# Will this change to a Trainium2 kernel pass its check?

The kernel runs 3 model parts in a row (whispd, granmoe, helium) on the 8 cores of one Trainium2 chip. It is written with Tile and Bass and kept as a source tree under src/, which a build step joins into one file. The check builds it, runs it in the instruction-level simulator with the race detector on, and compares the outputs with a reference. The source before the change passes.

## The change

~~~diff
--- a/src/common/exchange.py
+++ b/src/common/exchange.py
@@ -1,27 +1,33 @@
+from contextlib import contextmanager
 from concourse import bass, mybir
 from concourse.replica_groups import get_hbm_peer
 from src.common.dt import GROUP
-def broadcast(k, dst, src, stream=None, **pattern):
-    with k.tc.collective(replica_groups=GROUP, shared_outs=[dst], sems=1, stream=stream) as cc:
-        inc = cc.remote_dma_broadcast_einops(dst, src, remote_sem=cc.sems[0], **pattern)
-        cc.wait_inc(cc.sems[0], inc, acquire=[dst])
-def all_gather(k, dst, src, pattern, stream=None):
-    broadcast(k, dst, src, stream, repeat=pattern)
-def all_to_all(k, dst, src, pattern, stream=None):
-    broadcast(k, dst, src, stream, rearrange=pattern)
-def to_pair(k, stream, sends):
-    dsts = [dst for dst, _, _ in sends]
-    with k.tc.collective(replica_groups=GROUP, shared_outs=dsts, sems=1, stream=stream) as cc:
-        sem = cc.sems[0]
-        for arm in k.tc.SwitchCoreId([mybir.EngineType.Pool], n=128):
+class Exchange:
+    def __init__(self, cc, dsts):
+        self.cc, self.dsts = cc, dsts
+    def broadcast(self, src, hold=False, **pattern):
+        [dst] = self.dsts
+        inc = self.cc.remote_dma_broadcast_einops(dst, src, remote_sem=self.cc.sems[0], **pattern)
+        self.cc.wait_inc(self.cc.sems[0], inc, acquire=[dst], block_collective=hold)
+    def gather(self, src, pattern, hold=False):
+        self.broadcast(src, hold, repeat=pattern)
+    def scatter(self, src, pattern, hold=False):
+        self.broadcast(src, hold, rearrange=pattern)
+    def to_pair(self, tc, srcs, engines):
+        sem = self.cc.sems[0]
+        for arm in tc.SwitchCoreId([mybir.EngineType.Pool], n=128):
             peer = get_hbm_peer(arm.pa)
-            cc.remote_dma_fused([
+            self.cc.remote_dma_fused([
                 bass.RemoteDMATransfer(
-                    dma_engine_mask=engines & peer.peer_dma_mask,
+                    dma_engine_mask=mask & peer.peer_dma_mask,
                     srcs=[src],
                     dsts=[bass.Dst(dst, rid=peer.peer_routing_id, pnc=peer.peer_pid, write_sem=sem.sem)],
                 )
-                for dst, src, engines in sends
+                for dst, src, mask in zip(self.dsts, srcs, engines, strict=True)
             ])
-        cc.wait_inc(sem, sum(e.bit_count() for _, _, e in sends), acquire=dsts)
+        self.cc.wait_inc(sem, sum(e.bit_count() for e in engines), acquire=self.dsts)
+@contextmanager
+def opened(k, *dsts, stream=None):
+    with k.tc.collective(replica_groups=GROUP, shared_outs=list(dsts), sems=1, stream=stream) as cc:
+        yield Exchange(cc, list(dsts))
 
--- a/src/common/stream.py
+++ b/src/common/stream.py
@@ -5,10 +5,6 @@
     buf: str
     src: object
     part: object = slice(None)
-def pieces(buf, src, width=256):
-    for at in range(0, src.shape[2], width):
-        cols = slice(at, at + width)
-        yield Load(buf, src[:, :, cols], (slice(None), slice(None), cols))
 class Gate(NamedTuple):
     mark: str
 class Stream:
--- a/src/common/transpose.py
+++ b/src/common/transpose.py
@@ -1,5 +1,5 @@
-def blocks(k, out, x, which, rows):
-    x = x[:rows, :].rearrange("t (p c) -> t c p", p=128)
+def blocks(k, out, x, which, rows, major="p"):
+    x = x[:rows, :].rearrange("t (p c) -> t c p" if major == "p" else "t (c p) -> t c p", p=128)
     for i, c in enumerate(which):
         k.nc.tensor.transpose(out[:, i, :rows], x[:, c, :], k["ident"][:rows, :rows])
 
--- a/src/granmoe/loads.py
+++ b/src/granmoe/loads.py
@@ -1,4 +1,4 @@
-from src.common.stream import Gate, Load, pieces
+from src.common.stream import Gate, Load
 def loads(k, parts):
     names = {"g": "gate", "u": "up", "d": "down"}
     for part in parts.split():
@@ -6,7 +6,7 @@
             yield Gate(part[1:-1])
             continue
         src = k.ins[f"granmoe_w_{names[part[0]]}"][int(part[1]), :, :].rearrange("(k p) f -> p k f", p=128)
-        yield from pieces("w" + part, src)
+        yield Load("w" + part, src)
 def gates(k):
     yield Load("gates", k.ins["granmoe_gates"][:, :])
 
--- a/src/granmoe/plan.py
+++ b/src/granmoe/plan.py
@@ -16,7 +16,7 @@
     *[Buf(f"ehT{i}", (128, FT, T), BF16, "g_exp", "g_exp") for i in range(2)],
     Buf("yb", (T, D), BF16, "g_exp", "g_mix"),
     Buf("y5", (128, DT, 24), BF16, "g_mix", "g_mix"),
-    Buf("rx5", (128, 8, DT * 24), BF16, "g_exp", "h_in"),
+    Buf("rx5", (128, 8, DT * 24), BF16, "w_sum", "h_in"),
     Buf("rx6", (128, D), BF16, "g_exp", "h_mix"),
     Buf("sel16", (T, ROWS), BF16, "w_in", "g_mix"),
     Buf("sum16", (128, ROWS), BF16, "w_in", "h_mix"),
--- a/src/granmoe/result.py
+++ b/src/granmoe/result.py
@@ -1,15 +1,10 @@
 from src.common.dt import ALU, F32
-from src.common.exchange import all_gather, all_to_all
 from src.granmoe.config import DT, MIX, ROWS
-def hand_over(k, tokens, bank):
-    n = 24
-    ps = k.banks.tile(bank, (128, DT, n), F32, "y5_ps")
+def tokens(k, which, bank):
+    ps = k.banks.tile(bank, (128, DT, 24), F32, "y5_ps")
     for c in range(DT):
-        k.nc.tensor.matmul(ps[:, c, :], k["yb"][:, c * 128:(c + 1) * 128], k["ident"][:, tokens], start=True, stop=True)
+        k.nc.tensor.matmul(ps[:, c, :], k["yb"][:, c * 128:(c + 1) * 128], k["ident"][:, which], start=True, stop=True)
     k.nc.vector.tensor_copy(k["y5"][:], ps[:])
-    all_gather(k, k["rx5"][:], k["y5"][:].rearrange("p c t -> p (c t)"), "R p n -> S p R n")
-def scatter(k):
-    all_to_all(k, k["rx6"][:], k["yb"][:], "R (S t) d -> S (R t) d", "side")
 def rows(k, bank):
     for n in range(2):
         cols = slice(n * 512, (n + 1) * 512)
@@ -18,7 +13,6 @@
         for lo, hi in ((0, 512),) if n == 0 else ((512, 768), (768, 1024)):
             x = k["x16"][:, lo % 768:lo % 768 + hi - lo]
             k.nc.vector.scalar_tensor_tensor(k["y16"][:, lo:hi], ps[:, lo - 512 * n:hi - 512 * n], MIX, x, ALU.mult, ALU.add)
-def gather(k):
-    all_gather(k, k["rx7"][:], k["y16"][:], "R t d -> S (R t) d", "side")
+def store(k):
     k.nc.sync.dma_start(out=k.outs[1][:, :], in_=k["rx7"][:])
 
--- a/src/helium/out.py
+++ b/src/helium/out.py
@@ -1,6 +1,5 @@
 from concourse import bass
 from src.common.dt import ALU, F32
-from src.common.exchange import all_gather
 from src.common.gemm import chain
 from src.helium.config import B, D, DT, E, G, OUT
 def run(k):
@@ -11,6 +10,6 @@
     first = k.ids.dve % 4 * OUT
     x = k["hxn"][:].rearrange("b c f -> b (c f)")[:, bass.ds(first, OUT)]
     nc.vector.tensor_tensor(k["hy"][:], y[:], x, ALU.add)
-    all_gather(k, k["rx9"][:], k["hy"][:], "R b c -> S b R c")
-    nc.sync.dma_start(out=k.outs[2][:, :], in_=k["rx9"][:].rearrange("b r c -> b (r c)"))
+def store(k):
+    k.nc.sync.dma_start(out=k.outs[2][:, :], in_=k["rx9"][:].rearrange("b r c -> b (r c)"))
 
--- a/src/schedule.py
+++ b/src/schedule.py
@@ -2,7 +2,8 @@
 from src.common import consts, ids, norms, stream, vectors, warm
 from src.common.background import Background
 from src.common.dt import ACT
-from src.common.exchange import all_gather
+from src.common.exchange import opened
+from src.common.stream import Gate
 from src.granmoe import config as gconfig, enter as genter, experts, loads as gloads, plan as gplan, result as gresult, select
 from src.helium import attn, config as hconfig, enter as henter, loads as hloads, out, past, plan as hplan, qkv as hqkv, rope
 from src.whispd import config as wconfig, cross_attn, enter, ffn, loads as wloads, masks, memory, out_proj, plan, qkv, result, self_attn
@@ -16,15 +17,20 @@
     return [*small, *plan.BUFS, *gplan.BUFS, *hplan.BUFS]
 def loads(k):
     yield from wloads.loads(k)
+    yield Gate("mix1")
     yield from hloads.past(k)
-    yield from hloads.weights(k, "kv")
+    yield Gate("keys")
     yield from wloads.second(k)
+    yield Gate("mix2")
     for group in hconfig.VECTORS:
         yield from vectors.loads(k, group)
     yield from gloads.gates(k)
     yield from hloads.trig(k)
-    yield from gloads.loads(k, "g0 u0 d0 g1 u1 d1 g2 u2 d2 g3 u3 d3")
-    yield from hloads.weights(k, "qo")
+    yield from gloads.loads(k, "g0 u0 d0")
+    yield from hloads.weights(k, "k")
+    yield Gate("low")
+    yield from gloads.loads(k, "g1 u1 d1 g2 u2 d2 g3 u3 d3")
+    yield from hloads.weights(k, "vqo")
 def setup(k):
     k.ids = ids.Ids(k.nc)
     k.vec = vectors.Vectors(k, GROUPS)
@@ -33,90 +39,113 @@
     k.nc.scalar.preload_act_table_set(norms.TABLES)
     consts.make(k)
     ids.load(k)
-    warm.run(k, 16, 7)
     k.vec.widen(wconfig.VECTORS[0])
 def late_setup(k):
     g = k.nc.gpsimd
     masks.run(k)
     qkv.set_ones(k, k["v1"])
     g.memset(k["pT1"][:, :, 96:], 0.0)
-    memory.twice(k)
     qkv.set_ones(k, k["cv0"])
     for m in ("mix1", "mix2"):
         g.memset(k[m][64:128, 1, :], 0.0)
+    memory.twice(k)
     enter.residual(k)
+def self_attention(k, bg):
+    with opened(k, k["rx1"][:]) as x:
+        late_setup(k)
+        k.stage("w_qkv")
+        qkv.run(k)
+        k.stage("w_self")
+        self_attn.run(k, bg)
+        k.stage("w_mix1")
+        x.gather(k["mix1"][:], "R p a t -> S p R a t")
+    with opened(k, *memory.key_parts(k, 1), stream="keys") as x:
+        bg.step(7)
+        x.to_pair(k.tc, memory.key_parts(k, 0), memory.ENGINES)
+    k.vec.widen(wconfig.VECTORS[2], 6)
+    k.nc.gpsimd.memset(k["pT2"][:, :, 96:], 0.0)
+def cross_attention(k, bg):
+    with opened(k, *memory.value_parts(k, 1), stream="values") as x:
+        def fill():
+            bg.drain()
+            x.to_pair(k.tc, memory.value_parts(k, 0), memory.ENGINES)
+        k.stage("w_out1")
+        out_proj.run(k, "mix1", "rx1", "woA", "woB", "xb1", "x_1", "h2", "h2T", "whispd_g_c", "whispd_b_c", fill)
+    with opened(k, k["rx2"][:]) as x:
+        k.stage("w_cq")
+        cross_attn.queries(k)
+        select.run(k)
+        k.stage("w_cross")
+        cross_attn.run(k)
+        k.stage("w_mix2")
+        x.gather(k["mix2"][:], "R p a t -> S p R a t")
+    cross_attn.residual(k)
+    past.zeros(k)
+    past.run(k, (4, 5), (0, 1))
+    warm.run(k, 6, 6)
+def feed_forward(k):
+    with opened(k, k["rx3"][:]) as x:
+        k.stage("w_out2")
+        out_proj.run(k, "mix2", "rx2", "wcoA", "wcoB", "xb2", "x_2", "h3", "h3T", "whispd_g_m", "whispd_b_m", lambda: past.run(k, (6,), (2,)))
+        k.nc.scalar.preload_act_table(ACT.Gelu_apprx_tanh)
+        k.stage("w_up")
+        ffn.up(k)
+        k.nc.scalar.preload_act_table_set(norms.TABLES)
+        k.stage("w_down")
+        ffn.down(k)
+        k.stage("w_sum")
+        x.gather(k["part"][:LOW, :], "R p d -> S p R d", hold=True)
+    with opened(k, k["rx3b"][:], stream="side") as x:
+        x.gather(k["part"][LOW:, :], "R p d -> S p R d")
+    k.vec.widen(hconfig.VECTORS[0], 2)
+    rope.make(k, 3)
+    warm.run(k, 12, 0)
 def whispd(k):
     bg = Background(memory.units(k))
     enter.run(k)
     k.vec.widen(wconfig.VECTORS[1], 4)
-    late_setup(k)
-    k.stage("w_qkv")
-    qkv.run(k)
-    k.stage("w_self")
-    self_attn.run(k, bg)
-    k.stage("w_mix1")
-    all_gather(k, k["rx1"][:], k["mix1"][:], "R p a t -> S p R a t")
-    bg.step(7)
-    memory.send_keys(k)
-    k.vec.widen(wconfig.VECTORS[2])
-    k.nc.gpsimd.memset(k["pT2"][:, :, 96:], 0.0)
-    select.run(k)
-    k.stage("w_out1")
-    def fill():
-        bg.drain()
-        memory.send_values(k)
-    out_proj.run(k, "mix1", "rx1", "woA", "woB", "xb1", "x_1", "h2", "h2T", "whispd_g_c", "whispd_b_c", fill)
-    k.stage("w_cq")
-    cross_attn.queries(k)
-    k.stage("w_cross")
-    cross_attn.run(k)
-    k.stage("w_mix2")
-    all_gather(k, k["rx2"][:], k["mix2"][:], "R p a t -> S p R a t")
-    past.zeros(k)
-    past.run(k, (4, 5), (0, 1))
-    k.stage("w_out2")
-    out_proj.run(k, "mix2", "rx2", "wcoA", "wcoB", "xb2", "x_2", "h3", "h3T", "whispd_g_m", "whispd_b_m", lambda: past.run(k, (6,), (2,)))
-    k.nc.scalar.preload_act_table(ACT.Gelu_apprx_tanh)
-    k.stage("w_up")
-    ffn.up(k)
-    k.nc.scalar.preload_act_table_set(norms.TABLES)
-    k.stage("w_down")
-    ffn.down(k)
-    k.stage("w_sum")
-    all_gather(k, k["rx3"][:], k["part"][:LOW, :], "R p d -> S p R d")
-    all_gather(k, k["rx3b"][:], k["part"][LOW:, :], "R p d -> S p R d", "side")
-    k.vec.widen(hconfig.VECTORS[0], 2)
-    rope.make(k, 3)
-    warm.run(k, 6, 0)
+    self_attention(k, bg)
+    cross_attention(k, bg)
+    feed_forward(k)
 def granmoe(k):
-    k.stage("g_in")
-    genter.run(k, (6, 7))
-    k.stage("g_exp")
-    experts.run(k, lambda: genter.token_norms(k, 4))
-    k.stage("g_mix")
-    gresult.hand_over(k, hconfig.ROWS, 0)
+    with opened(k, k["rx5"][:]) as x:
+        k.stage("g_in")
+        genter.run(k, (6, 7))
+        k.stage("g_exp")
+        experts.run(k, lambda: genter.token_norms(k, 4))
+        k.stage("g_mix")
+        gresult.tokens(k, hconfig.ROWS, 0)
+        x.gather(k["y5"][:].rearrange("p c t -> p (c t)"), "R p n -> S p R n", hold=True)
+    with opened(k, k["rx6"][:], stream="side") as x:
+        x.scatter(k["yb"][:], "R (S t) d -> S (R t) d")
     k.nc.scalar.preload_act_table_set(norms.TABLES)
     result.high(k, 1)
     result.rows(k, 2)
     genter.own_rows(k, 3)
-    gresult.scatter(k)
 def helium(k):
-    k.stage("h_in")
-    henter.run(k)
-    henter.token_norms(k)
-    k.stage("h_qkv")
-    hqkv.run(k)
-    gresult.rows(k, 6)
-    gresult.gather(k)
-    k.stage("h_attn")
-    attn.run(k)
-    k.stage("h_mix")
-    all_gather(k, k["rx8"][:], k["hmix"][:], "R p n -> S p R n")
+    with opened(k, k["rx7"][:], stream="side") as x:
+        k.stage("h_in")
+        henter.run(k)
+        henter.token_norms(k)
+        k.stage("h_qkv")
+        hqkv.run(k)
+        gresult.rows(k, 6)
+        x.gather(k["y16"][:], "R t d -> S (R t) d")
+    with opened(k, k["rx8"][:]) as x:
+        k.stage("h_attn")
+        attn.run(k)
+        k.stage("h_mix")
+        x.gather(k["hmix"][:], "R p n -> S p R n")
+    gresult.store(k)
     henter.natural(k)
-    k.stage("h_out")
-    out.run(k)
+    warm.run(k, 8, 1)
+    with opened(k, k["rx9"][:]) as x:
+        k.stage("h_out")
+        out.run(k)
+        x.gather(k["hy"][:], "R b c -> S b R c")
+    out.store(k)
 def run(k):
-    with k.tc.manual_schedule(engines={EngineType.PE, EngineType.Activation, EngineType.DVE}):
+    with k.tc.manual_schedule(engines={EngineType.PE, EngineType.Activation, EngineType.DVE, EngineType.Pool}):
         setup(k)
         whispd(k)
         granmoe(k)
--- a/src/whispd/config.py
+++ b/src/whispd/config.py
@@ -18,6 +18,6 @@
 VECTORS = [
     Group("vec_in", tuple(Vec(f"whispd_{n}", D) for n in ("g_a", "b_a"))),
     Group("vec_qk", tuple(Vec(f"whispd_b_{n}", COLS, "r") for n in ("q", "k", "ck", "cq"))),
-    Group("vec_w", tuple(Vec(f"whispd_{n}", D) for n in ("g_c", "b_c", "g_m", "b_m", "b_up"))),
+    Group("vec_w", tuple(Vec(f"whispd_{n}", D, "c") for n in ("g_c", "b_c", "g_m", "b_m", "b_up"))),
 ]
 
--- a/src/whispd/cross_attn.py
+++ b/src/whispd/cross_attn.py
@@ -4,8 +4,9 @@
 from src.whispd.mix import divide, turn
 from src.whispd.qkv import V, project
 from src.whispd.self_attn import head
+def residual(k):
+    k.nc.gpsimd.tensor_tensor(k["xb2"][:], k["x_1"][:], k["bco_row"][:], ALU.add)
 def queries(k):
-    k.nc.gpsimd.tensor_tensor(k["xb2"][:], k["x_1"][:], k["bco_row"][:], ALU.add)
     for j, (name, cols, rows) in enumerate((("cqA", slice(0, 128), 128), ("cqB", slice(128, COLS), 64))):
         ps = k.banks.tile(j, (rows, HALF), F32, "cq_ps")
         project(k, ps[:], k["wcq"], cols, k["h2T"], slice(0, HALF))
@@ -22,7 +23,9 @@
         k = self.k
         s = k.banks.tile(2 * (self.scored % 2), (HALF, 2, 512), F32, "s2_ps")
         for n in range(2):
-            k.nc.tensor.matmul(s[:, n, :384], head(k, "cqA", "cqB", h), keys(k, h, j, n * 384, 384), start=True, stop=True)
+            mm = k.nc.tensor.matmul(s[:, n, :384], head(k, "cqA", "cqB", h), keys(k, h, j, n * 384, 384), start=True, stop=True)
+            if j:
+                k.marks.setdefault("keys", mm)
         k.nc.vector.reduce_max(self.part[:, self.scored:self.scored + 1], s[:, :, :384], axis=XY)
         self.scored += 1
         if j:
--- a/src/whispd/enter.py
+++ b/src/whispd/enter.py
@@ -3,12 +3,12 @@
 from src.common.consts import eps
 from src.common.dt import ACT, ALU, BF16, F32
 from src.whispd.config import HALF, LN_EPS
-def turn(k, h, hT, gain, bias, banks, rows):
+def turn(k, h, hT, gain, bias, banks, rows, major="p"):
     for j in range(2):
         which = range(3 * j, 3 * j + 3)
         t = k.banks.tile(banks[j], (128, 3, rows * len(h)), BF16, "hT_ps")
         for n, one in enumerate(h):
-            transpose.blocks(k, t[:, :, n * rows:(n + 1) * rows], one, which, rows)
+            transpose.blocks(k, t[:, :, n * rows:(n + 1) * rows], one, which, rows, major)
         for i, c in enumerate(which):
             g, b = k.vec.col(gain, c), k.vec.col(bias, c)
             if j:
--- a/src/whispd/ffn.py
+++ b/src/whispd/ffn.py
@@ -5,7 +5,7 @@
     nc = k.nc
     for m in range(KT):
         ps = k.banks.tile(m, (128, HALF), F32, "up_ps")
-        chain(k, ps[:], ((k["wup"][:, c, m::KT], k["h3T"][:, c, :]) for c in range(KT)))
+        chain(k, ps[:], ((k["wup"][:, c, m * 128:(m + 1) * 128], k["h3T"][:, c, :]) for c in range(KT)))
         nc.scalar.activation(k["hidT"][:, m, :], ps[:], ACT.Gelu_apprx_tanh, bias=k.vec.col("whispd_b_up", m))
     nc.gpsimd.tensor_tensor(k["xb3"][:], k["x_2"][:], k["bdown_row"][:], ALU.add)
     nc.gpsimd.tensor_scalar(k["xb3"][:], k["xb3"][:], 0.25, None, ALU.mult)
--- a/src/whispd/loads.py
+++ b/src/whispd/loads.py
@@ -1,5 +1,5 @@
 from src.common import vectors
-from src.common.stream import Load, pieces
+from src.common.stream import Load
 from src.whispd.config import COLS, HALF, KT, LOW, VECTORS
 def wide(w):
     return w[:, :].rearrange("(p c) n -> p c n", c=KT)
@@ -31,12 +31,12 @@
     for part, src in zip("AB", heads(w["o"])):
         yield Load(f"wo{part}", src)
     yield from vectors.loads(k, later)
-    yield Load("wcq", wide(w["cq"]))
+    yield Load("wcq", rows(w["cq"]))
 def second(k):
     yield row(k, "co", HALF)
     for part, src in zip("AB", heads(k.ins["whispd_w_co"])):
-        yield from pieces(f"wco{part}", src)
+        yield Load(f"wco{part}", src)
     yield row(k, "down", HALF)
-    yield from pieces("wup", wide(k.ins["whispd_w_up"]))
-    yield from pieces("wdown", wide(k.ins["whispd_w_down"]))
+    for n in ("up", "down"):
+        yield Load(f"w{n}", rows(k.ins[f"whispd_w_{n}"]))
 
--- a/src/whispd/memory.py
+++ b/src/whispd/memory.py
@@ -1,6 +1,5 @@
 from src.common import transpose
 from src.common.dt import ACT, BF16, F32
-from src.common.exchange import to_pair
 from src.common.gemm import chain
 from src.whispd.config import COLS, E, KT
 from src.whispd.qkv import make_values
@@ -44,9 +43,9 @@
         values(k, i, RING[ring % 4])
         ring += 1
         yield
-def send_keys(k):
-    to_pair(k, "keys", [(k[f"ck{n}1"][:], k[f"ck{n}0"][:], e) for n, e in (("A", 0x00FF), ("B", 0xFF00))])
-def send_values(k):
-    parts = ((slice(0, 3), 0x00FF), (slice(3, 6), 0xFF00))
-    to_pair(k, "values", [(k["cv1"][:, s, :, :], k["cv0"][:, s, :, :], e) for s, e in parts])
+ENGINES = (0x00FF, 0xFF00)
+def key_parts(k, j):
+    return [k[f"ck{n}{j}"][:] for n in "AB"]
+def value_parts(k, j):
+    return [k[f"cv{j}"][:, s, :, :] for s in (slice(0, 3), slice(3, 6))]
 
--- a/src/whispd/out_proj.py
+++ b/src/whispd/out_proj.py
@@ -22,5 +22,5 @@
         norms.row_stats(k, k[x][:, cols], 1, stats, n)
     fill()
     norms.center(k, k[h][:], k[x][:], stats[:], mv[:], rstd[:], eps(k, LN_EPS, HALF))
-    turn(k, [k[h]], k[hT], gain, bias, (2, 3), HALF)
+    turn(k, [k[h]], k[hT], gain, bias, (2, 3), HALF, "c")
 
--- a/src/whispd/plan.py
+++ b/src/whispd/plan.py
@@ -22,7 +22,7 @@
     Buf("woB", (64, 4, D), BF16, "w_in", "w_out1"),
     *[Buf(n, (HALF, D), BF16, "w_in", "w_up") for n in ("bo_row", "bco_row", "bdown_row")],
     Buf("xb1", (HALF, D), F32, "w_in", "w_out1"),
-    Buf("x_1", (HALF, D), F32, "w_out1", "w_cq"),
+    Buf("x_1", (HALF, D), F32, "w_out1", "w_mix2"),
     Buf("h2", (HALF, D), BF16, "w_out1", "w_out1"),
     Buf("h2T", (128, KT, HALF), BF16, "w_out1", "w_cq"),
     *[Buf(n, (128, KT, COLS), BF16, "w_in", {"wcq": "w_cq", "wck": "w_out1", "wcv": "w_cross"}[n]) for n in ("wcq", "wck", "wcv")],
@@ -42,7 +42,7 @@
     Buf("rx2", (128, 8, 2, HALF), BF16, "w_in", "w_out2"),
     Buf("wcoA", (128, 4, D), BF16, "w_in", "w_out2"),
     Buf("wcoB", (64, 4, D), BF16, "w_in", "w_out2"),
-    Buf("xb2", (HALF, D), F32, "w_cq", "w_out2"),
+    Buf("xb2", (HALF, D), F32, "w_mix2", "w_out2"),
     Buf("x_2", (HALF, D), F32, "w_out2", "w_up"),
     Buf("h3", (HALF, D), BF16, "w_out2", "w_out2"),
     Buf("h3T", (128, KT, HALF), BF16, "w_out2", "w_up"),
~~~

## Review

The diff removes pieces from src/common/stream.py and adds Gate marks named mix1, keys, mix2 and low to the load order in src/schedule.py. How does the stream treat a Gate whose mark is set or missing, and on what does each load wait?

~~~text
$ cat -n src/common/stream.py | sed -n '1,60p'
1	from typing import NamedTuple
2	from src.common import order
3	RING = 24
4	class Load(NamedTuple):
5	    buf: str
6	    src: object
7	    part: object = slice(None)
8	def pieces(buf, src, width=256):
9	    for at in range(0, src.shape[2], width):
10	        cols = slice(at, at + width)
11	        yield Load(buf, src[:, :, cols], (slice(None), slice(None), cols))
12	class Gate(NamedTuple):
13	    mark: str
14	class Stream:
15	    def __init__(self, k, loads):
16	        self.k, self.loads, self.next, self.count = k, list(loads), 0, 0
17	        self.held = None
18	        self.sems = [k.tc.alloc_semaphore(f"load{i}") for i in range(RING)]
19	    def advance(self):
20	        k = self.k
21	        while self.next < len(self.loads):
22	            one = self.loads[self.next]
23	            if isinstance(one, Gate):
24	                if one.mark not in k.marks:
25	                    return
26	                self.held = k.marks[one.mark]
27	                self.next += 1
28	                continue
29	            if not k.arena.open(one.buf):
30	                return
31	            first = self.next
32	            while self.next < len(self.loads) and getattr(self.loads[self.next], "buf", None) == one.buf:
33	                self.next += 1
34	            self.issue(self.loads[first:self.next])
35	    def issue(self, parts):
36	        k, sem = self.k, self.sems[self.count % RING]
37	        self.count += 1
38	        tile = k[parts[0].buf]
39	        with k.tc.tile_critical(name=f"load_{parts[0].buf}", done={(sem, 16 * len(parts)): [tile[:]]}) as section:
40	            for one in parts:
41	                k.nc.sync.dma_start(out=tile[one.part], in_=one.src).then_inc(sem, 16)
42	        if self.held is not None:
43	            order.after(k, section, self.held, "loads wait for the exchange")
44	            self.held = None
~~~

Lines 23-34 and 42-44 answer it: a Gate whose mark is absent from k.marks stops the stream, and a Gate that passes sets held, which orders the next load after the marked instruction. An absent mark would starve every later load. Which lines set the marks mix1, keys, mix2 and low, and where does advance appear?

~~~text
$ grep -rnE 'marks|Gate|advance\(|wcq|xb2|"x_1"|h2T|RING|\.col\(|def after|"low"' src
src/schedule.py:68:    out_proj.run(k, "mix1", "rx1", "woA", "woB", "xb1", "x_1", "h2", "h2T", "whispd_g_c", "whispd_b_c", fill)
src/schedule.py:78:    out_proj.run(k, "mix2", "rx2", "wcoA", "wcoB", "xb2", "x_2", "h3", "h3T", "whispd_g_m", "whispd_b_m", lambda: past.run(k, (6,), (2,)))
src/common/ctx.py:8:        self.marks = {}
src/common/ctx.py:13:        self.stream.advance()
src/common/stream.py:3:RING = 24
src/common/stream.py:12:class Gate(NamedTuple):
src/common/stream.py:18:        self.sems = [k.tc.alloc_semaphore(f"load{i}") for i in range(RING)]
src/common/stream.py:19:    def advance(self):
src/common/stream.py:23:            if isinstance(one, Gate):
src/common/stream.py:24:                if one.mark not in k.marks:
src/common/stream.py:26:                self.held = k.marks[one.mark]
src/common/stream.py:36:        k, sem = self.k, self.sems[self.count % RING]
src/common/order.py:6:def after(k, one, earlier, reason):
src/whispd/cross_attn.py:8:    k.nc.gpsimd.tensor_tensor(k["xb2"][:], k["x_1"][:], k["bco_row"][:], ALU.add)
src/whispd/cross_attn.py:11:        project(k, ps[:], k["wcq"], cols, k["h2T"], slice(0, HALF))
src/whispd/cross_attn.py:12:        k.nc.vector.tensor_scalar(k[name][:], ps[:], k.vec.col("whispd_b_cq", j, rows), None, ALU.add)
src/whispd/plan.py:25:    Buf("x_1", (HALF, D), F32, "w_out1", "w_cq"),
src/whispd/plan.py:27:    Buf("h2T", (128, KT, HALF), BF16, "w_out1", "w_cq"),
src/whispd/plan.py:28:    *[Buf(n, (128, KT, COLS), BF16, "w_in", {"wcq": "w_cq", "wck": "w_out1", "wcv": "w_cross"}[n]) for n in ("wcq", "wck", "wcv")],
src/whispd/plan.py:45:    Buf("xb2", (HALF, D), F32, "w_cq", "w_out2"),
src/whispd/enter.py:13:            g, b = k.vec.col(gain, c), k.vec.col(bias, c)
src/whispd/memory.py:8:RING = (4, 5, 6, 7)
src/whispd/memory.py:19:        k.nc.scalar.activation(k["ckA0"][:, cols], ps[:], ACT.Identity, bias=k.vec.col("whispd_b_ck"))
src/whispd/memory.py:26:    k.nc.gpsimd.tensor_copy(k["bck2"][0:64, :], k.vec.col("whispd_b_ck", 1, 64))
src/whispd/memory.py:27:    k.nc.gpsimd.tensor_copy(k["bck2"][64:128, :], k.vec.col("whispd_b_ck", 1, 64))
src/whispd/memory.py:36:            turn(k, i, RING[ring % 4])
src/whispd/memory.py:40:            keys(k, n, part, RING[ring % 4])
src/whispd/memory.py:44:        values(k, i, RING[ring % 4])
src/whispd/ffn.py:9:        nc.scalar.activation(k["hidT"][:, m, :], ps[:], ACT.Gelu_apprx_tanh, bias=k.vec.col("whispd_b_up", m))
src/whispd/out_proj.py:20:        k.marks.setdefault(mark, first)
src/whispd/loads.py:34:    yield Load("wcq", wide(w["cq"]))
src/whispd/qkv.py:23:        nc.vector.tensor_scalar(k["q" + part][:], ps[:, :HALF], k.vec.col("whispd_b_q", i, rows), None, ALU.add)
src/whispd/qkv.py:24:        nc.vector.tensor_scalar(k["k" + part][:], ps[:, HALF:], k.vec.col("whispd_b_k", i, rows), None, ALU.add)
src/granmoe/enter.py:14:                k.marks.setdefault("low", sums(k, ps[:, i, h, :], k["rx3"], 3 * j + i, h, LOW))
src/granmoe/loads.py:1:from src.common.stream import Gate, Load, pieces
src/granmoe/loads.py:6:            yield Gate(part[1:-1])
~~~

Marks are set at src/whispd/out_proj.py:20 (mark argument mix1, mix2), src/granmoe/enter.py:14 (low) and, by the diff, in cross_attn.py (keys). Hazards named: stream stopped by a Gate; weight, bias and activation layouts that disagree; x_1, xb2 and rx5 lifetimes; collective order on Pool; semaphore counts. How are wcq, the wide and rows views and the former wup view laid out in src/whispd/loads.py?

~~~text
$ cat -n src/whispd/loads.py | sed -n '1,50p'
1	from src.common import vectors
2	from src.common.stream import Load, pieces
3	from src.whispd.config import COLS, HALF, KT, LOW, VECTORS
4	def wide(w):
5	    return w[:, :].rearrange("(p c) n -> p c n", c=KT)
6	def rows(w):
7	    return w[:, :].rearrange("(k p) n -> p k n", p=128)
8	def row(k, name, parts=128):
9	    return Load(f"b{name}_row", k.ins[f"whispd_b_{name}"][:].partition_broadcast(parts))
10	def heads(w):
11	    w = w[:, :].rearrange("(g j) n -> j g n", j=COLS)
12	    return w[:128], w[128:]
13	def loads(k):
14	    w = {n: k.ins[f"whispd_w_{n}"] for n in ("q", "k", "v", "o", "cq", "ck", "cv")}
15	    x, mem = k.ins["whispd_x"], rows(k.ins["whispd_mem"])
16	    inward, qk, later = VECTORS
17	    yield Load("x2", x[:2 * LOW, :].rearrange("(i t) d -> t i d", i=2), slice(0, LOW))
18	    yield Load("x2", x[2 * LOW:, :].rearrange("(i t) d -> t i d", i=2), slice(LOW, HALF))
19	    yield from vectors.loads(k, inward)
20	    for n in "qk":
21	        yield Load(f"w{n}", wide(w[n]))
22	    yield from vectors.loads(k, qk)
23	    yield Load("wv", wide(w["v"]))
24	    yield row(k, "v", 1)
25	    for i in range(2):
26	        yield Load(f"mem{i}", mem[:, 3 * i:3 * i + 3, :])
27	    yield Load("wck", wide(w["ck"]))
28	    yield row(k, "o", HALF)
29	    yield Load("wcv", wide(w["cv"]))
30	    yield row(k, "cv", 1)
31	    for part, src in zip("AB", heads(w["o"])):
32	        yield Load(f"wo{part}", src)
33	    yield from vectors.loads(k, later)
34	    yield Load("wcq", wide(w["cq"]))
35	def second(k):
36	    yield row(k, "co", HALF)
37	    for part, src in zip("AB", heads(k.ins["whispd_w_co"])):
38	        yield from pieces(f"wco{part}", src)
39	    yield row(k, "down", HALF)
40	    yield from pieces("wup", wide(k.ins["whispd_w_up"]))
41	    yield from pieces("wdown", wide(k.ins["whispd_w_down"]))
~~~

The same grep places col calls in enter.py:13 and ffn.py:9, among others, and the diff changes vec_w to the mode "c". How do the load and the col lookup in src/common/vectors.py treat the modes, and does mode "c" match a view with p innermost?

~~~text
$ cat -n src/common/vectors.py | sed -n '1,70p'
1	from typing import NamedTuple
2	from src.common.arena import Buf
3	from src.common.dt import BF16, F32, P
4	from src.common.stream import Load
5	class Vec(NamedTuple):
6	    name: str
7	    size: int
8	    major: str = "p"
9	    @property
10	    def tiles(self):
11	        return -(-self.size // P)
12	class Group(NamedTuple):
13	    name: str
14	    vecs: tuple
15	    @property
16	    def major(self):
17	        return self.vecs[0].major
18	    @property
19	    def columns(self):
20	        return sum(v.tiles for v in self.vecs)
21	    @property
22	    def staged(self):
23	        if self.major == "p":
24	            return (P, self.columns)
25	        return (self.columns, P) if self.major == "c" else (len(self.vecs), self.vecs[0].size)
26	def bufs(groups, first, last):
27	    for g in groups:
28	        yield Buf(g.name + "_b", g.staged, BF16, first, last)
29	        yield Buf(g.name, (P, g.columns), F32, first, last)
30	def loads(k, group):
31	    at = 0
32	    for i, v in enumerate(group.vecs):
33	        src = k.ins[v.name]
34	        if v.major == "p":
35	            yield Load(group.name + "_b", src[:].rearrange("(p c) -> p c", p=P), (slice(None), slice(at, at + v.tiles)))
36	        elif v.major == "c":
37	            yield Load(group.name + "_b", src[:].rearrange("(r c) -> r c", c=P), slice(at, at + v.tiles))
38	        else:
39	            yield Load(group.name + "_b", src[:].rearrange("(r c) -> r c", r=1), slice(i, i + 1))
40	        at += v.tiles
41	class Vectors:
42	    def __init__(self, k, groups):
43	        self.k, self.at = k, {}
44	        for g in groups:
45	            at = 0
46	            for i, v in enumerate(g.vecs):
47	                self.at[v.name] = (g.name, i, len(g.vecs)) if g.major == "r" else (g.name, at, 1)
48	                at += v.tiles
49	    def widen(self, group, bank=None):
50	        nc, b, out = self.k.nc, self.k[group.name + "_b"], self.k[group.name]
51	        if group.major == "p":
52	            nc.gpsimd.tensor_copy(out[:], b[:])
53	            return
54	        n, width = b.shape
55	        ident = self.k["ident"][:n, :n]
56	        t = self.k.banks.tile(bank, (P, group.columns), BF16, "vec_t")
57	        for c in range(-(-width // P)):
58	            w = min(P, width - c * P)
59	            nc.tensor.transpose(t[:w, c * n:(c + 1) * n], b[:, c * P:c * P + w], ident)
60	            nc.vector.tensor_copy(out[:w, c * n:(c + 1) * n], t[:w, c * n:(c + 1) * n])
61	    def col(self, name, i=0, rows=P):
62	        group, at, step = self.at[name]
63	        return self.k[group][:rows, at + i * step:at + i * step + 1]
64	    def cols(self, name, lo, hi):
65	        group, at, step = self.at[name]
66	        assert step == 1
67	        return self.k[group][:, at + lo:at + hi]
~~~

Line 34 loads wcq with p outermost before; the diff's rows view gives row c*128+p at partition p, which matches the new "t (c p)" transpose, and lines 36-37 with 63 of vectors.py give the matching bias columns. The grep put the stage-driven advance at ctx.py:13, so line 29 of stream.py turns on the arena: when does open allow a buffer, and how are places shared?

~~~text
$ cat -n src/common/arena.py | sed -n '1,80p'
1	from typing import NamedTuple
2	from src.common.dt import nbytes
3	LIMIT = 200 * 1024
4	STEP = 64
5	class Buf(NamedTuple):
6	    name: str
7	    shape: tuple
8	    dtype: object
9	    first: str
10	    last: str
11	def lay_out(bufs, stages):
12	    at = {s: i for i, s in enumerate(stages)}
13	    span = {b.name: (at[b.first], at[b.last], -(-nbytes(b.shape, b.dtype) // STEP) * STEP) for b in bufs}
14	    assert len(span) == len(bufs), "two buffers of one name"
15	    placed, offsets = [], {}
16	    for b in sorted(bufs, key=lambda b: (span[b.name][0] - span[b.name][1], -span[b.name][2])):
17	        first, last, size = span[b.name]
18	        assert first <= last, b
19	        busy = sorted((o, o + n) for o, n, f, l in placed if f <= last and first <= l)
20	        o = 0
21	        for lo, hi in busy:
22	            if o + size <= lo:
23	                break
24	            o = max(o, hi)
25	        placed.append((o, size, first, last))
26	        offsets[b.name] = o
27	    top = max(o + n for o, n, _, _ in placed)
28	    assert top <= LIMIT, f"SBUF plan takes {top} of {LIMIT} bytes"
29	    return offsets, top
30	class Arena:
31	    def __init__(self, pool, bufs, stages):
32	        self.pool, self.bufs, self.tiles = pool, {b.name: b for b in bufs}, {}
33	        self.at = {s: i for i, s in enumerate(stages)}
34	        self.now = 0
35	        self.offsets, self.top = lay_out(bufs, stages)
36	    def open(self, name):
37	        return self.at[self.bufs[name].first] <= self.now
38	    def __getitem__(self, name):
39	        b = self.bufs[name]
40	        assert self.at[b.first] <= self.now <= self.at[b.last], f"{name} is used outside its stages ({b.first} to {b.last})"
41	        if name not in self.tiles:
42	            self.tiles[name] = self.pool.tile(list(b.shape), b.dtype, name=name, offset=self.offsets[name])
43	        return self.tiles[name]
~~~

Those views also make the ffn slice m*128 and mode "c" of b_up agree on hidden unit m*128+p. The diff opens rx3, rx5, rx7, rx8 and rx9 one stage or more before their gather, and it moves select and the loads. What first and last stage do the whispd Bufs have, and where does the stage order start?

~~~text
$ grep -rnE 'Buf\("(rx|past|h|k|v|wk|wv|g|u|w|y|x|s|part|mix|b|c|p|id)|STAGES|"w_in w_|for n in .*Buf|Buf\(f' src
src/main.py:7:        k = Ctx(tc, ins, outs, sbuf, psum, schedule.bufs(), schedule.STAGES)
src/schedule.py:10:STAGES = ["w_in", "w_qkv", "w_self", "w_mix1", "w_out1", "w_cq", "w_cross", "w_mix2", "w_out2", "w_up", "w_down", "w_sum",
src/common/ids.py:10:    return [Buf("place", (P, 2), F32, first, last)]
src/common/consts.py:7:        Buf("ident", (P, P), BF16, first, last),
src/whispd/plan.py:5:    Buf("x2", (HALF, 2, D), BF16, "w_in", "w_in"),
src/whispd/plan.py:6:    Buf("h1", (HALF, 2, D), BF16, "w_in", "w_in"),
src/whispd/plan.py:7:    Buf("h1T", (128, KT, 2 * HALF), BF16, "w_in", "w_qkv"),
src/whispd/plan.py:9:    Buf("bv_row", (1, COLS), BF16, "w_in", "w_qkv"),
src/whispd/plan.py:12:    Buf("kA", (128, 2 * HALF), BF16, "w_qkv", "w_self"),
src/whispd/plan.py:13:    Buf("kB", (64, 2 * HALF), BF16, "w_qkv", "w_self"),
src/whispd/plan.py:14:    Buf("v1", (HALF, 2, HEADS, E + 1), BF16, "w_in", "w_self"),
src/whispd/plan.py:17:    Buf("pT1", (HALF, 6, 128), BF16, "w_in", "w_self"),
src/whispd/plan.py:18:    Buf("mixn1", (HALF, COLS), BF16, "w_self", "w_self"),
src/whispd/plan.py:19:    Buf("mix1", (128, 2, HALF), BF16, "w_in", "w_mix1"),
src/whispd/plan.py:20:    Buf("rx1", (128, 8, 2, HALF), BF16, "w_in", "w_out1"),
src/whispd/plan.py:21:    Buf("woA", (128, 4, D), BF16, "w_in", "w_out1"),
src/whispd/plan.py:22:    Buf("woB", (64, 4, D), BF16, "w_in", "w_out1"),
src/whispd/plan.py:24:    Buf("xb1", (HALF, D), F32, "w_in", "w_out1"),
src/whispd/plan.py:25:    Buf("x_1", (HALF, D), F32, "w_out1", "w_cq"),
src/whispd/plan.py:26:    Buf("h2", (HALF, D), BF16, "w_out1", "w_out1"),
src/whispd/plan.py:27:    Buf("h2T", (128, KT, HALF), BF16, "w_out1", "w_cq"),
src/whispd/plan.py:29:    Buf("bcv_row", (1, COLS), BF16, "w_in", "w_cross"),
src/whispd/plan.py:30:    *[Buf(f"mem{i}", (128, 3, D), BF16, "w_in", "w_mix1") for i in range(2)],
src/whispd/plan.py:32:    Buf("wck2", (128, KT, 128), BF16, "w_in", "w_out1"),
src/whispd/plan.py:33:    Buf("bck2", (128, 1), F32, "w_in", "w_out1"),
src/whispd/plan.py:34:    *[Buf(f"{n}{i}", (128, S // 2), BF16, "w_in", "w_cross") for n in ("ckA", "ckB") for i in range(2)],
src/whispd/plan.py:35:    *[Buf(f"cv{i}", (128, 6, HEADS, E + 1), BF16, "w_in", "w_cross") for i in range(2)],
src/whispd/plan.py:36:    Buf("cqA", (128, HALF), BF16, "w_cq", "w_cross"),
src/whispd/plan.py:37:    Buf("cqB", (64, HALF), BF16, "w_cq", "w_cross"),
src/whispd/plan.py:39:    Buf("pT2", (128, 36, 128), BF16, "w_mix1", "w_cross"),
src/whispd/plan.py:40:    Buf("mixn2", (HALF, COLS), BF16, "w_cross", "w_cross"),
src/whispd/plan.py:41:    Buf("mix2", (128, 2, HALF), BF16, "w_in", "w_mix2"),
src/whispd/plan.py:42:    Buf("rx2", (128, 8, 2, HALF), BF16, "w_in", "w_out2"),
src/whispd/plan.py:43:    Buf("wcoA", (128, 4, D), BF16, "w_in", "w_out2"),
src/whispd/plan.py:44:    Buf("wcoB", (64, 4, D), BF16, "w_in", "w_out2"),
src/whispd/plan.py:45:    Buf("xb2", (HALF, D), F32, "w_cq", "w_out2"),
src/whispd/plan.py:46:    Buf("x_2", (HALF, D), F32, "w_out2", "w_up"),
src/whispd/plan.py:47:    Buf("h3", (HALF, D), BF16, "w_out2", "w_out2"),
src/whispd/plan.py:48:    Buf("h3T", (128, KT, HALF), BF16, "w_out2", "w_up"),
src/whispd/plan.py:49:    Buf("xb3", (HALF, D), F32, "w_up", "w_down"),
(96 lines in all)
~~~

Line 37 of arena.py answers it: a load opens once the first stage is reached, line 40 asserts on each use, and line 19 of lay_out separates overlapping spans, so x_1, xb2 and wcq fit at the diff's stages. The list stopped at src/whispd/plan.py:49. Which spans do the receivers rx3 and rx3b, the granmoe buffers and the vector buffers have?

~~~text
$ grep -rnE 'Buf\(.*"(rx[0-9]b?|gates|y16|x16|h[a-z]+|sel[0-9a-z]*|part)"|for n in .*"[wgh]_|hpast|trig|vectors.bufs|Buf\(f|"g_in"|"w_sum", |"h_in",|norms.bufs|RING|def run|Pool' src
src/schedule.py:11:          "g_in", "g_exp", "g_mix", "h_in", "h_qkv", "h_attn", "h_mix", "h_out", "end"]
src/schedule.py:15:    small = [*consts.bufs("w_in", "end"), *ids.bufs("w_in", "end"), *vectors.bufs(GROUPS, "w_in", "h_in")]
src/schedule.py:25:    yield from hloads.trig(k)
src/schedule.py:92:    k.stage("g_in")
src/schedule.py:118:def run(k):
src/common/warm.py:2:def run(k, count, bank):
src/common/stream.py:3:RING = 24
src/common/stream.py:18:        self.sems = [k.tc.alloc_semaphore(f"load{i}") for i in range(RING)]
src/common/stream.py:36:        k, sem = self.k, self.sems[self.count % RING]
src/common/exchange.py:16:        for arm in k.tc.SwitchCoreId([mybir.EngineType.Pool], n=128):
src/whispd/cross_attn.py:46:def run(k):
src/whispd/masks.py:5:def run(k):
src/whispd/config.py:19:    Group("vec_in", tuple(Vec(f"whispd_{n}", D) for n in ("g_a", "b_a"))),
src/whispd/config.py:21:    Group("vec_w", tuple(Vec(f"whispd_{n}", D) for n in ("g_c", "b_c", "g_m", "b_m", "b_up"))),
src/whispd/plan.py:20:    Buf("rx1", (128, 8, 2, HALF), BF16, "w_in", "w_out1"),
src/whispd/plan.py:30:    *[Buf(f"mem{i}", (128, 3, D), BF16, "w_in", "w_mix1") for i in range(2)],
src/whispd/plan.py:34:    *[Buf(f"{n}{i}", (128, S // 2), BF16, "w_in", "w_cross") for n in ("ckA", "ckB") for i in range(2)],
src/whispd/plan.py:35:    *[Buf(f"cv{i}", (128, 6, HEADS, E + 1), BF16, "w_in", "w_cross") for i in range(2)],
src/whispd/plan.py:42:    Buf("rx2", (128, 8, 2, HALF), BF16, "w_in", "w_out2"),
src/whispd/plan.py:53:    Buf("part", (HALF, D), BF16, "w_in", "w_sum"),
src/whispd/plan.py:57:    Buf("rx3", (LOW, 8, D), BF16, "w_mix2", "g_in"),
src/whispd/plan.py:58:    Buf("rx3b", (HALF - LOW, 8, D), BF16, "w_mix2", "g_mix"),
src/whispd/enter.py:18:def run(k):
src/whispd/memory.py:8:RING = (4, 5, 6, 7)
src/whispd/memory.py:36:            turn(k, i, RING[ring % 4])
src/whispd/memory.py:40:            keys(k, n, part, RING[ring % 4])
src/whispd/memory.py:44:        values(k, i, RING[ring % 4])
src/whispd/self_attn.py:26:def run(k, bg):
src/whispd/out_proj.py:8:def run(k, mark, rx, wA, wB, residual, x, h, hT, gain, bias, fill):
src/whispd/qkv.py:14:def run(k):
src/granmoe/experts.py:25:def run(k, first):
src/granmoe/plan.py:6:    *[Buf(f"wg{e}", (128, DT, F), BF16, FROM[e], "g_exp") for e in range(4)],
src/granmoe/plan.py:7:    *[Buf(f"wu{e}", (128, DT, F), BF16, FROM[e], "g_exp") for e in range(4)],
src/granmoe/plan.py:8:    *[Buf(f"wd{e}", (128, FT, D), BF16, FROM[e], "g_exp") for e in range(4)],
src/granmoe/plan.py:9:    Buf("gates", (T, 4), BF16, "w_in", "g_exp"),
src/granmoe/plan.py:10:    Buf("xT", (128, UNIQUE, T), BF16, "g_in", "h_in"),
src/granmoe/plan.py:11:    Buf("xgT", (128, DT, T), BF16, "g_in", "g_exp"),
src/granmoe/plan.py:12:    Buf("sqT", (128, UNIQUE, T), BF16, "g_in", "g_exp"),
src/granmoe/plan.py:15:    *[Buf(f"{n}{i}", (T, F), BF16, "g_exp", "g_exp") for n in ("sg", "hid") for i in range(2)],
src/granmoe/plan.py:16:    *[Buf(f"ehT{i}", (128, FT, T), BF16, "g_exp", "g_exp") for i in range(2)],
(88 lines in all)
~~~

Line 10 of src/schedule.py starts the stage list; the load list, which the diff reorders, starts at line 17. The diff lines show where each Gate now stands among the loads. Which stages follow w_sum, and which loads stood ahead of which in the source that passed?

~~~text
$ cat -n src/schedule.py | sed -n '1,60p'
1	from concourse.mybir import EngineType
2	from src.common import consts, ids, norms, stream, vectors, warm
3	from src.common.background import Background
4	from src.common.dt import ACT
5	from src.common.exchange import all_gather
6	from src.granmoe import config as gconfig, enter as genter, experts, loads as gloads, plan as gplan, result as gresult, select
7	from src.helium import attn, config as hconfig, enter as henter, loads as hloads, out, past, plan as hplan, qkv as hqkv, rope
8	from src.whispd import config as wconfig, cross_attn, enter, ffn, loads as wloads, masks, memory, out_proj, plan, qkv, result, self_attn
9	from src.whispd.config import LOW
10	STAGES = ["w_in", "w_qkv", "w_self", "w_mix1", "w_out1", "w_cq", "w_cross", "w_mix2", "w_out2", "w_up", "w_down", "w_sum",
11	          "g_in", "g_exp", "g_mix", "h_in", "h_qkv", "h_attn", "h_mix", "h_out", "end"]
12	GROUPS = [*wconfig.VECTORS, *hconfig.VECTORS]
13	SHARDS = {**wconfig.SHARDS, **gconfig.SHARDS, **hconfig.SHARDS}
14	def bufs():
15	    small = [*consts.bufs("w_in", "end"), *ids.bufs("w_in", "end"), *vectors.bufs(GROUPS, "w_in", "h_in")]
16	    return [*small, *plan.BUFS, *gplan.BUFS, *hplan.BUFS]
17	def loads(k):
18	    yield from wloads.loads(k)
19	    yield from hloads.past(k)
20	    yield from hloads.weights(k, "kv")
21	    yield from wloads.second(k)
22	    for group in hconfig.VECTORS:
23	        yield from vectors.loads(k, group)
24	    yield from gloads.gates(k)
25	    yield from hloads.trig(k)
26	    yield from gloads.loads(k, "g0 u0 d0 g1 u1 d1 g2 u2 d2 g3 u3 d3")
27	    yield from hloads.weights(k, "qo")
28	def setup(k):
29	    k.ids = ids.Ids(k.nc)
30	    k.vec = vectors.Vectors(k, GROUPS)
31	    k.stream = stream.Stream(k, loads(k))
32	    k.stage("w_in")
33	    k.nc.scalar.preload_act_table_set(norms.TABLES)
34	    consts.make(k)
35	    ids.load(k)
36	    warm.run(k, 16, 7)
37	    k.vec.widen(wconfig.VECTORS[0])
38	def late_setup(k):
39	    g = k.nc.gpsimd
40	    masks.run(k)
41	    qkv.set_ones(k, k["v1"])
42	    g.memset(k["pT1"][:, :, 96:], 0.0)
43	    memory.twice(k)
44	    qkv.set_ones(k, k["cv0"])
45	    for m in ("mix1", "mix2"):
46	        g.memset(k[m][64:128, 1, :], 0.0)
47	    enter.residual(k)
48	def whispd(k):
49	    bg = Background(memory.units(k))
50	    enter.run(k)
51	    k.vec.widen(wconfig.VECTORS[1], 4)
52	    late_setup(k)
53	    k.stage("w_qkv")
54	    qkv.run(k)
55	    k.stage("w_self")
56	    self_attn.run(k, bg)
57	    k.stage("w_mix1")
58	    all_gather(k, k["rx1"][:], k["mix1"][:], "R p a t -> S p R a t")
59	    bg.step(7)
60	    memory.send_keys(k)
~~~

The stage list runs to end, and in the old order past and the kv weights stood ahead of second. rx3 and rx3b start at w_mix2, where the diff opens rx3. Not yet shown: from which stage do rx7, rx8, rx9 and the helium weights exist, given that the diff opens these receivers at g_mix, h_qkv and h_mix?

~~~text
$ grep -rnE '"rx[6-9]|FROM|Buf\(.*"(h|g|w)_[a-z]+", "(g|h)_|"x_1"|bdown_row|bco_row' src
src/schedule.py:68:    out_proj.run(k, "mix1", "rx1", "woA", "woB", "xb1", "x_1", "h2", "h2T", "whispd_g_c", "whispd_b_c", fill)
src/schedule.py:114:    all_gather(k, k["rx8"][:], k["hmix"][:], "R p n -> S p R n")
src/whispd/cross_attn.py:8:    k.nc.gpsimd.tensor_tensor(k["xb2"][:], k["x_1"][:], k["bco_row"][:], ALU.add)
src/whispd/plan.py:23:    *[Buf(n, (HALF, D), BF16, "w_in", "w_up") for n in ("bo_row", "bco_row", "bdown_row")],
src/whispd/plan.py:25:    Buf("x_1", (HALF, D), F32, "w_out1", "w_cq"),
src/whispd/plan.py:54:    Buf("y0Tb", (128, KT, 64), BF16, "g_mix", "g_mix"),
src/whispd/plan.py:55:    Buf("y0", (128, D), BF16, "g_mix", "g_mix"),
src/whispd/plan.py:56:    Buf("y0b", (64, D), BF16, "g_mix", "g_mix"),
src/whispd/ffn.py:10:    nc.gpsimd.tensor_tensor(k["xb3"][:], k["x_2"][:], k["bdown_row"][:], ALU.add)
src/granmoe/result.py:12:    all_to_all(k, k["rx6"][:], k["yb"][:], "R (S t) d -> S (R t) d", "side")
src/granmoe/result.py:17:        k.nc.tensor.matmul(ps[:], k["sum16"][:], k["rx6"][:, cols], start=True, stop=True)
src/granmoe/result.py:22:    all_gather(k, k["rx7"][:], k["y16"][:], "R t d -> S (R t) d", "side")
src/granmoe/result.py:23:    k.nc.sync.dma_start(out=k.outs[1][:, :], in_=k["rx7"][:])
src/granmoe/plan.py:4:FROM = ("w_in", "w_mix1", "w_mix2", "w_up")
src/granmoe/plan.py:6:    *[Buf(f"wg{e}", (128, DT, F), BF16, FROM[e], "g_exp") for e in range(4)],
src/granmoe/plan.py:7:    *[Buf(f"wu{e}", (128, DT, F), BF16, FROM[e], "g_exp") for e in range(4)],
src/granmoe/plan.py:8:    *[Buf(f"wd{e}", (128, FT, D), BF16, FROM[e], "g_exp") for e in range(4)],
src/granmoe/plan.py:9:    Buf("gates", (T, 4), BF16, "w_in", "g_exp"),
src/granmoe/plan.py:10:    Buf("xT", (128, UNIQUE, T), BF16, "g_in", "h_in"),
src/granmoe/plan.py:11:    Buf("xgT", (128, DT, T), BF16, "g_in", "g_exp"),
src/granmoe/plan.py:12:    Buf("sqT", (128, UNIQUE, T), BF16, "g_in", "g_exp"),
src/granmoe/plan.py:13:    Buf("rstd_g", (T, 1), F32, "g_exp", "g_exp"),
src/granmoe/plan.py:14:    Buf("weight", (T, 4), F32, "g_exp", "g_exp"),
src/granmoe/plan.py:15:    *[Buf(f"{n}{i}", (T, F), BF16, "g_exp", "g_exp") for n in ("sg", "hid") for i in range(2)],
src/granmoe/plan.py:16:    *[Buf(f"ehT{i}", (128, FT, T), BF16, "g_exp", "g_exp") for i in range(2)],
src/granmoe/plan.py:17:    Buf("yb", (T, D), BF16, "g_exp", "g_mix"),
src/granmoe/plan.py:18:    Buf("y5", (128, DT, 24), BF16, "g_mix", "g_mix"),
src/granmoe/plan.py:19:    Buf("rx5", (128, 8, DT * 24), BF16, "g_exp", "h_in"),
src/granmoe/plan.py:20:    Buf("rx6", (128, D), BF16, "g_exp", "h_mix"),
src/granmoe/plan.py:21:    Buf("sel16", (T, ROWS), BF16, "w_in", "g_mix"),
src/granmoe/plan.py:22:    Buf("sum16", (128, ROWS), BF16, "w_in", "h_mix"),
src/granmoe/plan.py:23:    Buf("x16", (ROWS, 768), BF16, "g_mix", "h_mix"),
src/granmoe/plan.py:24:    Buf("y16", (ROWS, D), BF16, "g_mix", "h_mix"),
src/granmoe/plan.py:25:    Buf("rx7", (T, D), BF16, "g_exp", "end"),
src/helium/plan.py:5:    Buf("hwq", (128, DT, G * E), BF16, "g_in", "h_qkv"),
src/helium/plan.py:8:    Buf("hwo", (128, DT, OUT), BF16, "g_in", "h_out"),
src/helium/plan.py:12:    Buf("trig", (2, 64), BF16, "w_in", "g_exp"),
src/helium/plan.py:16:    Buf("turn", (128, 128), F32, "w_sum", "h_qkv"),
src/helium/plan.py:17:    Buf("ones_f", (128, 128), F32, "w_sum", "h_attn"),
src/helium/plan.py:18:    Buf("hx", (128, UNIQUE, B), BF16, "h_in", "h_out"),
(61 lines in all)
~~~

The diff passes block_collective to wait_inc, and opens several collectives long before their send, on the default or a named stream. Where does the library treat block_collective, shared_outs and the collectives?

~~~text
$ grep -rnE 'block_collective|def collective|shared_outs|def wait_inc|class .*Collective' lib/concourse
(library or docs, not printed)
~~~

Receiver spans rx6 and rx7 start at g_exp, so g_mix opens them; wg1 to wg3 start by w_up and hwq, hwo at g_in, so loads after low open at g_exp. rx8 and rx9 were not shown. The library search pointed to tile.py from line 603. What does the collective's contract say of early opening and of waits?

~~~text
$ cat -n lib/concourse/tile.py | sed -n '603,682p'
(library or docs, not printed)
~~~

The tile.py contract answers it: the ready signal and the transfers issue on Pool's queue, where the token holds those of collectives that share one set of barrier semaphores to their order in the program. A ready signal waits, among others, for the arrivals announced so far on the slots of the collective before it under the same token, except those that it settled. Each gather in the diff stays inside its own opening. The open point is bco_row, now loaded behind the keys Gate. Do the cross_attn lines always score j=1, setting keys, before stage w_mix2, and need nothing from second?

~~~text
$ cat -n src/whispd/cross_attn.py | sed -n '1,66p'
1	from src.common import softmax
2	from src.common.dt import ALU, F32, XY
3	from src.whispd.config import COLS, HALF, SCALE
4	from src.whispd.mix import divide, turn
5	from src.whispd.qkv import V, project
6	from src.whispd.self_attn import head
7	def queries(k):
8	    k.nc.gpsimd.tensor_tensor(k["xb2"][:], k["x_1"][:], k["bco_row"][:], ALU.add)
9	    for j, (name, cols, rows) in enumerate((("cqA", slice(0, 128), 128), ("cqB", slice(128, COLS), 64))):
10	        ps = k.banks.tile(j, (rows, HALF), F32, "cq_ps")
11	        project(k, ps[:], k["wcq"], cols, k["h2T"], slice(0, HALF))
12	        k.nc.vector.tensor_scalar(k[name][:], ps[:], k.vec.col("whispd_b_cq", j, rows), None, ALU.add)
13	def keys(k, h, j, at, n):
14	    return (k[f"ckB{j}"][0:64, :] if h == 2 else k[f"ckA{j}"][64 * h:64 * h + 64, :])[:, at:at + n]
15	class Heads:
16	    def __init__(self, k):
17	        self.k, self.scored = k, 0
18	        self.part = k.small.tile([HALF, 6], F32, name="max2_part")
19	        self.mx = k.small.tile([HALF, 3], F32, name="max2")
20	        self.pv = k.banks.tile(7, (128, 3, V), F32, "pv2_ps")
21	    def scores(self, h, j):
22	        k = self.k
23	        s = k.banks.tile(2 * (self.scored % 2), (HALF, 2, 512), F32, "s2_ps")
24	        for n in range(2):
25	            k.nc.tensor.matmul(s[:, n, :384], head(k, "cqA", "cqB", h), keys(k, h, j, n * 384, 384), start=True, stop=True)
26	        k.nc.vector.reduce_max(self.part[:, self.scored:self.scored + 1], s[:, :, :384], axis=XY)
27	        self.scored += 1
28	        if j:
29	            softmax.row_max(k, self.mx[:, h:h + 1], self.part[:, 2 * h:2 * h + 2])
30	            softmax.neg_diag(k, k["diag2"][:, h, :], self.mx[:, h:h + 1], HALF)
31	    def weights(self, h, n):
32	        k = self.k
33	        st = k.banks.tile(4 + n, (128, 4, HALF), F32, "st2_ps")
34	        softmax.shift(k, st[:], k["diag2"][:, h:h + 1, :].to_broadcast([HALF, 4, HALF]), 128, start=True)
35	        for i in range(4):
36	            j, t = divmod(4 * n + i, 6)
37	            k.nc.tensor.matmul(st[:, i, :], keys(k, h, j, t * 128, 128), head(k, "cqA", "cqB", h), start=False, stop=i == 3)
38	        softmax.exp(k, k["pT2"][:, 12 * h + 4 * n:12 * h + 4 * n + 4, :HALF], st[:], SCALE)
39	    def mix(self, h, n):
40	        k = self.k
41	        for i in range(4 * n, 4 * n + 4):
42	            k.nc.tensor.matmul(self.pv[:, h, :], k["pT2"][:, 12 * h + i, :], k[f"cv{i // 6}"][:, i % 6, h, :], start=i == 0, stop=i == 11)
43	        if n == 2:
44	            divide(k, k["mixn2"], self.pv[:, h, :], h)
45	ORDER = "s00 s01 s10 w00 w01 w02 s11 m00 m01 m02 s20 w10 w11 w12 s21 m10 m11 m12 w20 w21 w22 m20 m21 m22"
46	def run(k):
47	    heads = Heads(k)
48	    steps = {"s": heads.scores, "w": heads.weights, "m": heads.mix}
49	    for step in ORDER.split():
50	        steps[step[0]](int(step[1]), int(step[2]))
51	    turn(k, k["mix2"], k["mixn2"], (0, 2))
~~~

Lines 45-50 of cross_attn.py answer it: step s01 scores head 0 with j=1, so keys is set in w_cross before w_mix2 advances the stream; lines 7-51 read nothing that second loads, except bco_row at line 8, which the diff moves. Still open are rx8, rx9, the ring of 24 load semaphores, select and wait_inc.

## Verdict

1. The change opens collectives early, schedules Pool manually, gates loads and relays weights.
2. Starved bco_row: second now waits for keys. ORDER (cross_attn.py:45) runs s01 in w_cross, which sets the mark; stage w_mix2 then advances the stream (stream.py:21-34). The xb2 add moves after that stage, with x_1 extended to w_mix2 and xb2 starting there (arena.py:40). The marked matmul needs no later load. Closed.
3. Other marks: out_proj.py:20 sets mix1 and mix2, granmoe/enter.py:14 sets low. Weights behind low open by g_exp (granmoe/plan.py:4-8, helium/plan.py:5-8). Closed as to opening.
4. Layout: turn "c" puts feature c*128+p at partition p, block c; rows does so for wcq and wup (loads.py:6-7), mode "c" for gains and b_up (vectors.py:36-37, 63). Slice m*128 of wup gives hidden m*128+p, matching wdown by rows, likely indexed by block. Closed but for the unread ffn.down.
5. Early openings: rx1, rx2, rx3, rx3b, rx6, rx7 exist when opened; rx5 is extended to w_sum. rx8 and rx9 are open, likely fine. Per tile.py:603-627 the ready signal waits, among others, for the arrivals announced so far on the slots of the previous collective with its token, except those that it settled; each send stays within its own opening, so no cycle was seen.
6. Open: reuse of the 24 load semaphores, select's move, blocking waits. The weight is likely low. The heaviest risk, step 2, comes out safe.

Forecast: passes.

## The check

~~~text
tile_stack_whispd_granmoe_helium.py: 47 modules, 1288 lines
Relative error of output 0 in the simulator: 4.667e-03
Relative error of output 1 in the simulator: 4.865e-03
Relative error of output 2 in the simulator: 5.770e-03
1 passed
~~~

## What the pass rests on

The check passed with relative errors from 4.667e-03 to 5.770e-03, which agrees with the forecast but does not show why. The load order now puts bco_row behind the keys Gate, and the stream moves at a stage call. Does moving the xb2 add ahead of stage w_mix2 alone make the check fail, and with which message?

The xb2 add on Pool reads bco_row, whose load stands behind Gate keys. The mark is set inside cross_attn.run, and the stream is advanced by the next stage call, w_mix2. The place of residual after that call guarantees that the load is issued in program order before the read. With the add ahead of that stage call, no write of bco_row stands before the read in program order. The kernel should then read unwritten SBUF. The span of xb2 is widened so that the assert in arena.py does not refuse first.

~~~diff
--- a/src/schedule.py
+++ b/src/schedule.py
@@ -77,9 +77,9 @@
         select.run(k)
         k.stage("w_cross")
         cross_attn.run(k)
+        cross_attn.residual(k)
         k.stage("w_mix2")
         x.gather(k["mix2"][:], "R p a t -> S p R a t")
-    cross_attn.residual(k)
     past.zeros(k)
     past.run(k, (4, 5), (0, 1))
     warm.run(k, 6, 6)
--- a/src/whispd/plan.py
+++ b/src/whispd/plan.py
@@ -42,7 +42,7 @@
     Buf("rx2", (128, 8, 2, HALF), BF16, "w_in", "w_out2"),
     Buf("wcoA", (128, 4, D), BF16, "w_in", "w_out2"),
     Buf("wcoB", (64, 4, D), BF16, "w_in", "w_out2"),
-    Buf("xb2", (HALF, D), F32, "w_mix2", "w_out2"),
+    Buf("xb2", (HALF, D), F32, "w_cross", "w_out2"),
     Buf("x_2", (HALF, D), F32, "w_out2", "w_up"),
     Buf("h3", (HALF, D), BF16, "w_out2", "w_out2"),
     Buf("h3T", (128, KT, HALF), BF16, "w_out2", "w_up"),
~~~

Bad read: the check likely stops in the simulator with an uninitialized read of bco_row by the tensor_tensor on Pool at src/whispd/cross_attn.py, in the function residual. No deadlock and no race message is expected.

~~~text
tile_stack_whispd_granmoe_helium.py: 47 modules, 1288 lines
E   concourse.bass_interp.WorkerFailure: Worker process crashed during simulation: 2 (exit code 1), 6 (exit code 1), 7 (exit code 1), 8 (exit code 1)
E   Worker 2 raised RuntimeError: Attempt to read data for sbuf tensor bco_row_1079 (id: 90) accessed memory that's uninitialized [len(self.mem_ids) = 178]
E   caused by RuntimeError: in instruction I-1080: OpDebugInfo(OpDebugInfoData { op_name: None, tensorizer_id: None, filename: Some("tile_stack_whispd_granmoe_helium.py"), lineno: Some(825), bass_funcname: Some("whispd_cross_attn__residual"), kernel_name: Some("test_tile_stack_whispd_granmoe_helium:timed_kernel"), 
E   (The other workers' errors are in this exception's `raised`, and on stderr.)
1 failed
~~~

## Why

In the changed src/schedule.py, the load of bco_row stands behind Gate("keys"). Step s01 in src/whispd/cross_attn.py sets that mark in w_cross, and the stage call w_mix2 then advances the stream. The xb2 add in residual comes after that call, and the check passed. The try moved the add ahead of the call and started xb2 at w_cross; worker 2 then raised an uninitialized read of bco_row in residual. The runs do not isolate the early collective openings, Pool's manual order, the reuse of the 24 load semaphores or the new layouts. In these runs, the add held where the load of bco_row had been issued before it in program order, and failed where it had not.

Read before the verdict: src/common/stream.py:1-60, src/whispd/loads.py:1-50, src/common/vectors.py:1-70, src/common/arena.py:1-80, src/schedule.py:1-60, lib/concourse/tile.py:603-682, src/whispd/cross_attn.py:1-66.
